# Will this change to a Trainium2 kernel pass its check?

The kernel runs 3 model parts in a row (gemma1b, dsv2, olmo1) on the 8 cores of one Trainium2 chip. It is written with Tile and Bass and kept as a source tree under src/, which a build step joins into one file. The check builds it, runs it in the instruction-level simulator with the race detector on, and compares the outputs with a reference. The source before the change passes.

## The change

~~~diff
--- a/src/common/stream.py
+++ b/src/common/stream.py
@@ -5,13 +5,22 @@
     def __init__(self, k, depth=16):
         self.k, self.depth, self.count = k, depth, 0
         self.ring = [k.tc.alloc_semaphore(f"stream{i}") for i in range(depth)]
-    def load(self, out, in_, after=(), run=None):
+        self.sums = [0] * depth
+        self.issued = []
+    def load(self, out, in_, after=(), run=None, ahead=None):
+        return self.pieces([(out, in_)], after, run, ahead)
+    def pieces(self, pairs, after=(), run=None, ahead=None):
         sp = self.k.sp
         sp.wait(after)
-        turn, slot = divmod(self.count, self.depth)
+        slot = self.count % self.depth
         self.count += 1
-        if turn:
-            sp.wait(Mark(self.ring[slot], 16 * turn))
-        sp.eng.dma_start(out=out, in_=in_, **({"max_dma_last_dim": run} if run else {})).then_inc(self.ring[slot], 16)
-        return Mark(self.ring[slot], 16 * (turn + 1))
+        if self.sums[slot]:
+            sp.wait(Mark(self.ring[slot], self.sums[slot]))
+        for out, in_ in pairs:
+            if ahead and len(self.issued) >= ahead:
+                sp.wait(self.issued[-ahead])
+            sp.eng.dma_start(out=out, in_=in_, **({"max_dma_last_dim": run} if run else {})).then_inc(self.ring[slot], 16)
+            self.sums[slot] += 16
+            self.issued.append(Mark(self.ring[slot], self.sums[slot]))
+        return self.issued[-1]
 
--- a/src/dsv2/inputs.py
+++ b/src/dsv2/inputs.py
@@ -12,13 +12,15 @@
     kv, raw = tiles(k.ins["dsv2_w_kv"], 0, 16), k.sb["d_wkv_raw"]
     k.m["d_wkv_raw"] = [k.stream.load(raw[:, :, 0:128], kv[:, :, bass.ds((k.sp_pid // 2) * 128, 128)], after),
                         k.stream.load(raw[:, :, 128:192], kv[:, :, 512:576])]
-def load_tiles(k, name, k0, k1, after=()):
+def load_tiles(k, name, k0, k1, after=(), ahead=None):
     out = {"w_q": "d_wq_raw", "w_lift": "d_lift", "w_o": "d_wo"}[name]
-    k.m.setdefault(("loaded", out), []).append(k.stream.load(k.sb[out][:, k0:k1, :], tiles(k.ins[f"dsv2_{name}"], k0, k1), after))
-def load_up(k, name, k0, after=()):
-    k1 = k0 + 4
-    out = k.sb[f"d_{name}"][:, FF * k0 : FF * k1].rearrange("p (k c) -> p k c", c=FF)
-    k.m.setdefault(f"d_{name}", []).append(k.stream.load(out, tiles(k.ins[f"dsv2_w_{name}"], k0, k1), after))
+    step = 4 if ahead else k1 - k0
+    pairs = [(k.sb[out][:, i : i + step, :], tiles(k.ins[f"dsv2_{name}"], i, i + step)) for i in range(k0, k1, step)]
+    k.m.setdefault(("loaded", out), []).append(k.stream.pieces(pairs, after, ahead=ahead))
+def load_up(k, name, after=(), ahead=None):
+    out = k.sb[f"d_{name}"][:, 0 : 16 * FF].rearrange("p (k c) -> p k c", c=FF)
+    src = tiles(k.ins[f"dsv2_w_{name}"], 0, 16)
+    k.m[f"d_{name}"] = k.stream.pieces([(out[:, i, :], src[:, i, :]) for i in range(16)], after, ahead=ahead)
 def pad(k, after):
     k.pool.wait(after)
     for name in ("d_gate", "d_up"):
@@ -27,9 +29,11 @@
     for rows in (slice(32, 64), slice(64, 128)):
         k.pool.wait(k.pool.last)
         k.m["d_down zeros"] = k.pool.done(k.nc.gpsimd.memset(k.sb["d_down"][rows, 5, :], 0.0))
-def load_down(k, hidden, after):
-    for j in hidden:
+def load_down(k, after, ahead=None):
+    pairs = []
+    for j in range(6):
         rows = 128 if j < 5 else HIDDEN[5][1]
-        src = k.ins["dsv2_w_down"][128 * j : 128 * j + rows, :]
-        k.m.setdefault("d_down", []).append(k.stream.load(k.sb["d_down"][0:rows, j, :], src, [after, k.m["folded"], k.m["d_down zeros"]], run=1024))
+        for cols in (slice(0, 1024), slice(1024, 2048)):
+            pairs.append((k.sb["d_down"][0:rows, j, cols], k.ins["dsv2_w_down"][128 * j : 128 * j + rows, cols]))
+    k.m["d_down"] = k.stream.pieces(pairs, [after, k.m["folded"], k.m["d_down zeros"]], run=1024, ahead=ahead)
 
--- a/src/phases/dsv2.py
+++ b/src/phases/dsv2.py
@@ -15,18 +15,11 @@
     lift.values(k, g, d)
     lift.scale_keys(k, g, 0, a)
     lift.scale_keys(k, g, 1, b)
-def stream_for_mlp(k, part):
-    if part == 0:
-        inputs.load_up(k, "gate", 0, [k.m["y", 0].ready, k.m["x1", 2], k.m["y_attn", 1]])
-        inputs.load_up(k, "gate", 4, k.m["y", 1].ready)
-        inputs.load_up(k, "gate", 8, k.m["yr", 1].ready)
-    elif part == 1:
-        inputs.load_tiles(k, "w_o", 0, 16, k.m["kvT", 0].ready)
-        for name, k0 in (("gate", 12), ("up", 0), ("up", 4), ("up", 8)):
-            inputs.load_up(k, name, k0)
-        inputs.load_up(k, "up", 12, k.m["d_mix", 0])
-    else:
-        inputs.load_down(k, range(6), k.m["xg", 0])
+def stream_for_mlp(k):
+    inputs.load_up(k, "gate", [k.m["x1", 2], k.m["y_attn", 1]], 3)
+    inputs.load_tiles(k, "w_o", 0, 16, ahead=2)
+    inputs.load_up(k, "up", ahead=3)
+    inputs.load_down(k, (), 2)
 def first_half(k):
     project.latents(k, 0, 4)
     late_end(k)
@@ -53,7 +46,6 @@
     attend.scores(k, 1, 0, 4)
     attend.scores(k, 1, 1, 5)
     out.send(k, 0, 2)
-    stream_for_mlp(k, 2)
     finish.spread_rows(k, 1)
     mlp.zero_rows(k)
     attend.softmax(k, 1, (4, 5))
@@ -66,8 +58,7 @@
     attend.mix(k, 1, 0, 0)
     attend.mix(k, 1, 1, 1)
 def dsv2_attention(k):
-    stream_for_mlp(k, 0)
+    stream_for_mlp(k)
     first_half(k)
-    stream_for_mlp(k, 1)
     second_half(k)
 
--- a/src/phases/mlp.py
+++ b/src/phases/mlp.py
@@ -1,4 +1,5 @@
 from src.common import act_tables
+from src.common.warm import warm
 from src.dsv2 import fold
 from src.dsv2 import inputs as d_inputs
 from src.gemma1b import attend, finish, inputs, mlp, out
@@ -45,10 +46,11 @@
         if n > 2:
             fold.fold_tile(k, "wq", n - 3)
     d_inputs.zero_down(k)
-    late(k, 0)
+    warm(k, 6, 6)
     finish.start(k, 0, 7)
     fold.fold_tile(k, "wq", 3)
     finish.end(k, 0, 4)
+    late(k, 0)
     late(k, 1)
     finish.send(k, 0, 5)
     fold.fold_tile(k, "wq", 4)
~~~

## Review

The change rewrites the stream ring, drops waits of the dsv2 weight loads and moves them earlier. What does src/phases/dsv2.py order before and after the loads, and which steps of first_half and second_half surround them?

~~~text
$ cat -n src/phases/dsv2.py | sed -n '1,75p'
1	from src.dsv2 import attend, inputs, lift, mlp, out, project
2	from src.gemma1b import finish
3	from src.gemma1b import mlp as g_mlp
4	from src.phases.mlp import gemma1b_down, late_end
5	def queries(k, g, banks):
6	    for part, bank in zip((2, 0, 1), banks):
7	        project.query_tile(k, g, part, bank)
8	    project.rotate_queries(k, g, banks[0])
9	def lift_half(k, g, banks):
10	    a, b, c, d = banks
11	    lift.latent_squares(k, g)
12	    lift.keys(k, g, 0, a)
13	    lift.keys(k, g, 1, b)
14	    lift.latent_scales(k, g, c)
15	    lift.values(k, g, d)
16	    lift.scale_keys(k, g, 0, a)
17	    lift.scale_keys(k, g, 1, b)
18	def stream_for_mlp(k, part):
19	    if part == 0:
20	        inputs.load_up(k, "gate", 0, [k.m["y", 0].ready, k.m["x1", 2], k.m["y_attn", 1]])
21	        inputs.load_up(k, "gate", 4, k.m["y", 1].ready)
22	        inputs.load_up(k, "gate", 8, k.m["yr", 1].ready)
23	    elif part == 1:
24	        inputs.load_tiles(k, "w_o", 0, 16, k.m["kvT", 0].ready)
25	        for name, k0 in (("gate", 12), ("up", 0), ("up", 4), ("up", 8)):
26	            inputs.load_up(k, name, k0)
27	        inputs.load_up(k, "up", 12, k.m["d_mix", 0])
28	    else:
29	        inputs.load_down(k, range(6), k.m["xg", 0])
30	def first_half(k):
31	    project.latents(k, 0, 4)
32	    late_end(k)
33	    project.rotate_keys(k, 0, 5)
34	    queries(k, 0, (5, 6, 7))
35	    g_mlp.late_product(k, 2)
36	    lift_half(k, 0, (4, 5, 2, 3))
37	    project.latents(k, 1, 0)
38	    attend.scores(k, 0, 0, 6)
39	    attend.scores(k, 0, 1, 7)
40	    attend.softmax(k, 0, (6, 7))
41	    project.rotate_keys(k, 1, 1)
42	    queries(k, 1, (5, 0, 1))
43	    attend.turn_probs(k, 0, 0, 2)
44	    attend.turn_probs(k, 0, 1, 3)
45	    attend.mix(k, 0, 0, 6)
46	    attend.mix(k, 0, 1, 7)
47	    finish.spread_rows(k, 0)
48	def second_half(k):
49	    gemma1b_down(k, 2)
50	    lift_half(k, 1, (4, 5, 0, 1))
51	    out.w_o(k, 0, 3)
52	    out.residual(k, 0, 3)
53	    attend.scores(k, 1, 0, 4)
54	    attend.scores(k, 1, 1, 5)
55	    out.send(k, 0, 2)
56	    stream_for_mlp(k, 2)
57	    finish.spread_rows(k, 1)
58	    mlp.zero_rows(k)
59	    attend.softmax(k, 1, (4, 5))
60	    finish.turn_all_rows(k, 0, (0, 1))
61	    finish.start(k, 2, 6)
62	    finish.turn_all_rows(k, 1, (2, 3))
63	    finish.end(k, 2, 7)
64	    attend.turn_probs(k, 1, 0, 2)
65	    attend.turn_probs(k, 1, 1, 3)
66	    attend.mix(k, 1, 0, 0)
67	    attend.mix(k, 1, 1, 1)
68	def dsv2_attention(k):
69	    stream_for_mlp(k, 0)
70	    first_half(k)
71	    stream_for_mlp(k, 1)
72	    second_half(k)
~~~

The old order put the gate loads from 0, 4 and 8 before first_half, w_o, the gate load from 12 and up after it, and down inside second_half at line 56; the new order puts all of them before first_half. Where are the tiles d_gate, d_up, d_down and d_wo placed in SBUF, and which lines allocate them?

~~~text
$ grep -rnE 'd_gate|d_up|d_down|d_wo|SBUF|addr|offset=|alias|overlay' src
src/olmo1/inputs.py:14:def load_wo(k, after):
src/main.py:23:    rows = k.rows = {name: nc.dram_tensor(f"rows_{name}", shape, BF, addr_space="Shared") for name, shape in shapes.items()}
src/gemma1b/inputs.py:38:def load_up(k, name, part, k0, k1, after=()):
src/gemma1b/inputs.py:42:def load_down(k, k0, k1, after=()):
src/phases/last.py:43:    inputs.load_wo(k, k.m["d_mix", 1].read)
src/phases/mlp.py:7:    inputs.load_up(k, "w_up", 1, 0, 9, k.m["hT", 0])
src/phases/mlp.py:10:    inputs.load_down(k, 0, 3)
src/phases/mlp.py:11:    inputs.load_down(k, 3, 7)
src/phases/attention.py:26:        inputs.load_up(k, "w_gate", 0, k0, k0 + 3)
src/phases/attention.py:29:        inputs.load_up(k, "w_up", 0, k0, k0 + 3)
src/phases/attention.py:120:    inputs.load_up(k, "w_up", 0, 6, 9, k.m["w parts", 0].ready)
src/phases/attention.py:121:    inputs.load_up(k, "w_gate", 1, 0, 9)
src/phases/dsv2.py:20:        inputs.load_up(k, "gate", 0, [k.m["y", 0].ready, k.m["x1", 2], k.m["y_attn", 1]])
src/phases/dsv2.py:21:        inputs.load_up(k, "gate", 4, k.m["y", 1].ready)
src/phases/dsv2.py:22:        inputs.load_up(k, "gate", 8, k.m["yr", 1].ready)
src/phases/dsv2.py:26:            inputs.load_up(k, name, k0)
src/phases/dsv2.py:27:        inputs.load_up(k, "up", 12, k.m["d_mix", 0])
src/phases/dsv2.py:29:        inputs.load_down(k, range(6), k.m["xg", 0])
src/common/arena.py:19:        self.tensors[name] = self.nc.alloc_sbuf_tensor_at(name, list(shape), dtype, offset=BASE + start + at)
src/dsv2/inputs.py:16:    out = {"w_q": "d_wq_raw", "w_lift": "d_lift", "w_o": "d_wo"}[name]
src/dsv2/inputs.py:18:def load_up(k, name, k0, after=()):
src/dsv2/inputs.py:24:    for name in ("d_gate", "d_up"):
src/dsv2/inputs.py:29:        k.m["d_down zeros"] = k.pool.done(k.nc.gpsimd.memset(k.sb["d_down"][rows, 5, :], 0.0))
src/dsv2/inputs.py:30:def load_down(k, hidden, after):
src/dsv2/inputs.py:34:        k.m.setdefault("d_down", []).append(k.stream.load(k.sb["d_down"][0:rows, j, :], src, [after, k.m["folded"], k.m["d_down zeros"]], run=1024))
src/dsv2/mlp.py:17:    return [_product(k, g, j, w, bank) for w, bank in zip(("d_gate", "d_up"), banks)]
src/dsv2/mlp.py:40:    k.pe.wait(k.m["d_down"], k.m["d_hid", g], k.banks.free[bank])
src/dsv2/mlp.py:44:            t = mm(k, y[:, s, :], sb["d_down"][:, j, 128 * m : 128 * m + 128], sb[f"d_hid{g}"][:, j, :], j == 0, j == 5, mark=j == 5)
src/dsv2/plan.py:5:    row("C", 0, ("d_wq", [128, 9, 384], BF), ("d_wkv", [128, 9, 192], BF), ("d_lift", [128, 4, 512], BF), ("d_wo", [128, 16, 256], BF),
src/dsv2/plan.py:6:        ("d_down", [128, 6, 2048], BF))
src/dsv2/plan.py:8:    assert at <= k.sb.at["d_down"] + 5 * 4096
src/dsv2/plan.py:9:    row("A", 0, ("d_gate", [128, 16 * FF + PAD], BF), ("d_up", [128, 16 * FF + PAD], BF))
src/dsv2/out.py:10:    k.pe.wait(k.m["d_mix", g], k.m["loaded", "d_wo"], k.banks.free[bank])
src/dsv2/out.py:13:            k.m["d_out", g] = mm(k, k.banks.acc(bank, 128, 128, 128 * m), sb["d_wo"][:, j, 128 * m : 128 * m + 128],
~~~

src/dsv2/plan.py lines 5 to 9 put d_wo and d_down in row C and d_gate, d_up in row A. Hazards to settle: overwritten tenants of A and C, the missing xg, kvT, d_mix and yr waits, ring counts, and blocked orders. Which other tensors are laid in these regions, and how large are they?

~~~text
$ grep -rnE 'row\(|place\(|^ +\(\"|\], (BF|F32|FP|F8)|^(FF|PAD|BASE|HIDDEN|SIZE|REGION)|def row|start =|self\.at|assert at| at = |Arena' src
src/olmo1/project.py:6:    temp = sb.tiny("o_rot_t", [128, 128], F32)
src/olmo1/project.py:10:    k.m["o_rot"] = stt(dve, sb.tiny("o_rot", [128, 128], BF)[:], k.c["swap128"], k.g["sin"], temp[:], ALU.mult, ALU.add)
src/olmo1/project.py:12:    k.m["ones_f"] = k.pool.done(k.nc.gpsimd.memset(sb.tiny("ones_f", [128, 1], F32)[:], 1.0))
src/olmo1/project.py:39:    scale = sb.tiny("o_scale", [128, 48], F32)
src/olmo1/plan.py:2:def place(k):
src/olmo1/plan.py:4:    row("B", 0, ("o_kT", [128, 96, 128], BF), ("o_w", [128, 3, 16, 256], BF))
src/olmo1/plan.py:5:    at = row("C", 0, ("o_v0", [128, 64, 128], BF), ("o_c", [128, 16, 48], BF), ("o_sq", [128, 16, 48], BF), ("o_mix", [128, 8, 2, 48], BF))
src/olmo1/plan.py:6:    assert at <= 22656
src/olmo1/plan.py:7:    row("A", 44160, ("y1T", [128, 8, 2, 48], BF))
src/olmo1/plan.py:8:    row("D", 46016, ("y1_first", [128, 2, 48], BF))
src/olmo1/plan.py:9:    row("D", 36864, ("o_v1", [128, 16, 128], BF))
src/olmo1/plan.py:10:    at = row("D", 46272, ("o_v2", [128, 16, 128], BF), ("o_wo", [128, 16, 256], BF))
src/olmo1/plan.py:11:    assert at == 58560
src/olmo1/plan.py:12:    at = row("D", 40960, ("o_e", [96, 128], F32), ("o_p", [96, 128], BF), ("o_pT", [128, 96], BF), ("o_qk", [128, 4, 48], BF),
src/olmo1/plan.py:13:             ("o_vT", [128, 96], F32), ("o_q", [128, 96], BF), ("o_qxk", [128, 96], F32))
src/olmo1/plan.py:14:    assert at <= 43712
src/olmo1/plan.py:15:    row("D", 25632, ("o_cg", [128, 16, 48], BF))
src/olmo1/plan.py:16:    row("D", 31232, ("o_s", [128, 96], F32))
src/olmo1/attend.py:19:    top, e_new, total, w = (sb.tiny(f"o_{n}", [PAIRS, 1], F32) for n in ("top", "e_new", "total", "w_new"))
src/olmo1/out.py:9:    y2 = sb.tiny("y2b", [128, 2, 48], BF)
src/olmo1/out.py:12:def rows(k, bank):
src/olmo1/out.py:13:    tok = k.sb.tiny("y2_tok", [48, 256], BF)
src/main.py:19:    gemma_plan.place(k)
src/main.py:20:    dsv2_plan.place(k)
src/main.py:21:    olmo1_plan.place(k)
src/gemma1b/config.py:7:HIDDEN = [(128 * j, min(128, FF - 128 * j)) for j in range(7)]
src/gemma1b/config.py:8:PAD = 128 * 7 - FF
src/gemma1b/inputs.py:20:def _by_row(k, name):
src/gemma1b/inputs.py:24:    batch.load(*_by_row(k, name))
src/gemma1b/inputs.py:27:    k.m[name] = k.stream.load(*_by_row(k, name), after)
src/gemma1b/turn_x.py:34:    k.m["pick"] = copy(k.dve, k.sb.tiny("pick", [128, 64], F32)[:], k.c["ident"][:, bass.ds(k.dve_pid % 2, 64, step=2)])
src/gemma1b/turn_x.py:38:        sb.tiny("x_ssq", [128, 3], F32)
src/gemma1b/turn_x.py:45:            sb.tiny(n, [128, 3], F32)
src/gemma1b/turn_x.py:61:        sb.tiny("q_ew", [128, 2], F32)
src/gemma1b/plan.py:4:def place(k):
src/gemma1b/plan.py:6:    row("A", 0, ("x_tok", [128, 3, 1152], BF), ("xT", [128, 9, 384], BF), ("w_k", [128, 9, 256], BF), ("w_v", [128, 9, 256], BF),
src/gemma1b/plan.py:7:        ("w_q", [128, 9, 256], BF), ("w_o", [128, 2, 1152], BF),
src/gemma1b/plan.py:8:        *((f"w_{way}{a}", [128 - 64 * a, 1152], BF) for way in ("src", "dst") for a in (0, 1)))
src/gemma1b/plan.py:9:    row("B", 0, ("w_gate", [128, KT * FF + PAD], BF), ("w_up", [128, KT * FF + PAD], BF), ("w_down", [128, 7, 1152], BF))
src/gemma1b/plan.py:10:    row("B", 24576, *((f"y0_side{g}", [128, KT, 128], BF) for g in (0, 1)))
(133 lines in all)
~~~

The list stopped at 40 of 133 lines: row A starts with x_tok, xT and the gemma weights, olmo1 puts o_v0 in row C, and the dsv2 rows were not reached. What are the tensors of rows A, C and D in src/gemma1b/plan.py, with offsets and sizes?

~~~text
$ grep -rnE 'row\("|^             |^        \*?\(|^ROW|^START|^BASE|^FF =|assert at|_plan|^[A-Z_, ]+ = ' src/gemma1b/plan.py
3:BLOCK = 8704
6:    row("A", 0, ("x_tok", [128, 3, 1152], BF), ("xT", [128, 9, 384], BF), ("w_k", [128, 9, 256], BF), ("w_v", [128, 9, 256], BF),
7:        ("w_q", [128, 9, 256], BF), ("w_o", [128, 2, 1152], BF),
8:        *((f"w_{way}{a}", [128 - 64 * a, 1152], BF) for way in ("src", "dst") for a in (0, 1)))
9:    row("B", 0, ("w_gate", [128, KT * FF + PAD], BF), ("w_up", [128, KT * FF + PAD], BF), ("w_down", [128, 7, 1152], BF))
10:    row("B", 24576, *((f"y0_side{g}", [128, KT, 128], BF) for g in (0, 1)))
11:    row("D", 43712, ("y0_rows0", [128, 1152], BF))
12:    row("D", 58560, ("y0_rows1", [128, 768], BF))
13:    row("D", 59840, ("pairs", [128, 64], BF), ("pairs8", [64, 32], BF))
15:    row("C", 22656, ("junk", [128, 3, 1152], BF), ("x48", [48, 1152], BF))
16:    at = row("D", 0, ("mask", [128, 2, 384], BF), ("cos", [128, 3, 128], BF), ("sin", [128, 3, 128], BF), ("head_gains", [1, 512], BF),
17:             ("ck", [128, 3, 256], F32), ("sk", [128, 3, 256], F32), ("cq", [128, 2, 256], F32), ("sq", [128, 2, 256], F32),
18:             ("kT", [128, 2, 384], BF), ("qT", [128, 2, 192], BF), ("v", [128, 3, 256], BF), ("t1", [128, 2, 256], F32),
19:             ("t2", [128, 2, 256], F32), ("kr", [128, 3, 256], BF), ("prob", [128, 2, 384], F32), ("probn", [128, 2, 384], BF),
20:             ("probT", [128, 3, 192], BF))
21:    at = row("D", at, ("mixT", [128, 2, 192], BF), ("cos_q", [128, 2, 128], BF), ("sin_q", [128, 2, 128], BF))
22:    assert at <= 32768
23:    at = row("D", 32768, ("xo", [128, KT, OWN], BF), ("x1", [128, KT, OWN], F32), ("nsq", [128, KT, OWN], BF), ("yg", [128, KT, OWN], F32))
25:        at = row("D", at, (f"h_src{g}", [128, KT, EACH], BF), (f"yr_src{g}", [128, KT + 2, EACH], BF))
26:    at = row("D", at, ("y0_tok", [16, 1152], BF))
27:    assert at <= 43712
29:        row("D", BLOCK * g + 4096, (f"y_src{g}", [128, 1152], BF), (f"y_dst{g}", [128, 1152], BF))
30:    row("D", BLOCK * 2, ("hT2", [128, 8, KT, EACH], BF), ("hid2", [128, 7, 128], BF), ("gate2", [128, 7, 128], BF))
31:    at = row("D", 43712, *((f"hT{g}", [128, 8, KT, EACH], BF) for g in (0, 1)), *((f"hid{g}", [128, 7, 128], BF) for g in (0, 1)),
32:             ("act1", [128, 2, 128], BF))
33:    assert at <= 58304
~~~

What do rows A, C and D hold in src/dsv2/plan.py, and at which offsets do they lie?

~~~text
$ cat -n src/dsv2/plan.py | sed -n '1,50p'
1	from src.common.kit import BF, F32
2	from src.dsv2.config import EACH, FF, GROUPS, PAD
3	def place(k):
4	    row = k.sb.row
5	    row("C", 0, ("d_wq", [128, 9, 384], BF), ("d_wkv", [128, 9, 192], BF), ("d_lift", [128, 4, 512], BF), ("d_wo", [128, 16, 256], BF),
6	        ("d_down", [128, 6, 2048], BF))
7	    at = row("C", 24704, ("d_wq_raw", [128, 16, 384], BF), ("d_wkv_raw", [128, 16, 192], BF))
8	    assert at <= k.sb.at["d_down"] + 5 * 4096
9	    row("A", 0, ("d_gate", [128, 16 * FF + PAD], BF), ("d_up", [128, 16 * FF + PAD], BF))
10	    at = row("D", 43712, *((f"yr{h}", [128, 8, 11, 16], BF) for h in (0, 1)),
11	             *((f"kvT{h}", [128, 512], BF) for h in (0, 1)), *((f"kv_src{h}", [128, 64], BF) for h in (0, 1)),
12	             *((f"k_raw{h}", [128, 128], BF) for h in (0, 1)))
13	    at = row("D", at, ("qn", [128, 2, 256], BF), ("q_raw", [128, 256], BF), ("q_rot", [128, 256], BF), ("d_t1", [128, 128], F32),
14	        ("d_t2", [128, 128], F32), ("d_cosT", [128, 256], BF), ("d_sinT", [128, 256], BF), ("d_mix_src", [128, 2, 128], BF),
15	        ("k_rot", [128, 256], BF), ("kn", [128, 2, 256], BF), ("fold", [128, 384], F32))
16	    assert k.sb.at["fold"] == 58304 and at <= 60096
17	    row("D", 56768, ("fold2", [128, 384], F32))
18	    row("D", 60096, ("x2", [128, 2, 256], F32))
19	    row("D", 0, ("lat_sq0", [128, 4, 128], BF), ("lat_r0", [128, 128], F32), ("d_prob0", [128, 2, 128], F32), ("d_probn0", [128, 2, 128], BF),
20	        ("d_probT0", [128, 2, 128], BF), ("d_v", [128, 2, 256], BF), ("d_mix0", [128, 8, 2, 128], BF))
21	    row("D", 8704, ("lat_sq1", [128, 4, 128], BF), ("lat_r1", [128, 128], F32), ("d_probn1", [128, 2, 256], BF), ("d_probT1", [128, 2, 256], BF))
22	    row("D", 13312, ("d_mix1", [128, 8, 2, 128], BF))
23	    row("D", 17408, ("xg1", [128, 8, 258], BF), ("d_prob1", [128, 2, 256], F32))
24	    row("D", 27136, ("xg0", [128, 8, 258], BF), ("xg_src", [128, 2, 258], BF))
25	    row("D", 2560, ("x2_sq", [128, 2, 256], BF))
26	    row("D", 0, ("r2", [128, 256], F32), ("d_a", [128, 6, EACH], BF))
27	    row("D", 3584, ("y1_tok", [128, 2, 256], BF), *((f"d_hid{g}", [128, 6, EACH], BF) for g in range(GROUPS)), ("y1b", [128, 2, 256], BF))
28	    row("D", 8704, *((f"d_y_src{g}", [128, 8, 2, EACH], BF) for g in range(GROUPS)))
29	    for g, place_ in enumerate((21536, 32768)):
30	        row("D", place_, (f"d_y_dst{g}", [128, 8, 2, EACH], BF))
~~~

Sizes: C has d_wq 6912, d_wkv 3456, d_lift 4096, d_wo 8192, so d_down spans 22656 to 47232 over d_wq_raw at 24704 and junk at 22656. The new ahead wait also targets a middle count of a ring semaphore. Which steps in src/phases/mlp.py finish folded, zero_down and late?

~~~text
$ cat -n src/phases/mlp.py | sed -n '1,80p'
1	from src.common import act_tables
2	from src.dsv2 import fold
3	from src.dsv2 import inputs as d_inputs
4	from src.gemma1b import attend, finish, inputs, mlp, out
5	UP = ((0, 2), (1, 3))
6	def stream_for_dsv2(k):
7	    inputs.load_up(k, "w_up", 1, 0, 9, k.m["hT", 0])
8	    d_inputs.load_kv(k)
9	    d_inputs.load_tiles(k, "w_lift", 0, 4)
10	    inputs.load_down(k, 0, 3)
11	    inputs.load_down(k, 3, 7)
12	    d_inputs.load_tiles(k, "w_q", 0, 16, [k.m["head scale", "q", 1], k.m["xo"]])
13	def gemma1b_down(k, g, banks=(0, 1, 2)):
14	    for c in range(3):
15	        mlp.down_part(k, g, c, banks[c], c == 1)
16	def beside_up(k, n):
17	    return {
18	        0: [lambda: attend.turn_probs(k, 1, 4), lambda: attend.mix(k, 1, 5)],
19	        1: [lambda: out.partial(k, 1, (6, 7, 5))],
20	        2: [lambda: fold.turn_tables(k, 4)],
21	        9: [lambda: out.late_residual(k, 0, 4, 5)],
22	        11: [lambda: out.late_residual(k, 1, 4, 5)],
23	        12: [lambda: out.late_residual(k, 2, 4, 5)],
24	        13: [lambda: out.late_residual(k, 3, 4, 5)],
25	    }.get(n, []) + {
26	        7: [lambda: fold.fold_tile(k, "wkv", 0), lambda: fold.fold_tile(k, "wkv", 1)],
27	        8: [lambda: fold.fold_tile(k, "wkv", 2), lambda: fold.fold_tile(k, "wkv", 3)],
28	        9: [lambda: fold.fold_tile(k, "wkv", 4), lambda: fold.fold_lift(k, 0)],
29	        10: [lambda: fold.fold_tile(k, "wkv", 5), lambda: fold.fold_lift(k, 1)],
30	        11: [lambda: fold.fold_tile(k, "wkv", 6), lambda: fold.fold_lift(k, 2)],
31	        12: [lambda: fold.fold_tile(k, "wkv", 7), lambda: fold.fold_lift(k, 3)],
32	        13: [lambda: fold.fold_tile(k, "wkv", 8)],
33	    }.get(n, [])
34	def late(k, j):
35	    mlp.late_tile(k, 2, j, UP[j % 2])
36	def gemma1b_mlp(k):
37	    for n, (g, j) in enumerate([(g, j) for js in (range(4), range(4, 7)) for g in (0, 1) for j in js]):
38	        mlp.up_tile(k, g, j, UP[j % 2])
39	        for step in beside_up(k, n):
40	            step()
41	    act_tables.use(k, "exp")
42	    d_inputs.pad(k, [k.m["x1", 2], k.m["y_attn", 1]])
43	    for n, bank in enumerate((4, 5, 6, 7, 4, 5)):
44	        mlp.down_part(k, n // 3, n % 3, bank, n % 3 == 1)
45	        if n > 2:
46	            fold.fold_tile(k, "wq", n - 3)
47	    d_inputs.zero_down(k)
48	    late(k, 0)
49	    finish.start(k, 0, 7)
50	    fold.fold_tile(k, "wq", 3)
51	    finish.end(k, 0, 4)
52	    late(k, 1)
53	    finish.send(k, 0, 5)
54	    fold.fold_tile(k, "wq", 4)
55	    late(k, 2)
56	    finish.start(k, 1, 6)
57	    fold.fold_tile(k, "wq", 5)
58	    finish.end(k, 1, 7)
59	    fold.fold_tile(k, "wq", 6)
60	    late(k, 3)
61	    finish.send(k, 1, 4)
62	    for j in (7, 8):
63	        fold.fold_tile(k, "wq", j)
64	def late_end(k):
65	    act_tables.use(k, "gelu")
66	    for j in (4, 5, 6):
67	        late(k, j)
68	    mlp.late_gelu(k, 2)
69	    act_tables.use(k, "exp")
~~~

src/phases/mlp.py lines 62 and 63 place the last wq folds, 7 and 8, ahead of dsv2_attention, and warm is new on bank 6, directly after zero_down. How does warm guard bank 6 and publish its release, where is folded set, and who waits for the d_ weight marks?

~~~text
$ grep -rnE 'warm|"folded"|zero_down|def (free|acc|take|wait|done)|banks\.(free|taken|held)\[[^]]*\] = |\bsp\.|"loaded"|m\[f?"d_|batch|k\.stream|eng\.dma_start|sync\b' src
src/olmo1/inputs.py:7:    k.m["keys", n] = k.stream.load(out, rows, after)
src/olmo1/inputs.py:10:    k.m["o_w", i] = [k.stream.load(k.sb["o_w"][:, i, k0 : k0 + 8], tiles(w, k0, k0 + 8), after) for k0 in (0, 8)]
src/olmo1/inputs.py:13:    k.m["o_v", part] = k.stream.load(out, _slots(k.ins["olmo1_v_past"], 16 * part, 16), after)
src/olmo1/inputs.py:15:    k.m["o_wo"] = k.stream.load(k.sb["o_wo"][:], tiles(k.ins["olmo1_w_o"], 0, 16), after)
src/olmo1/project.py:22:        c = k.banks.free[bank] = tt(k.dve, sb["o_c"][:, i, :], y[:, i, :], over_tiles(mean, 8), ALU.subtract)
src/olmo1/project.py:42:    k.m["o_scale"] = k.banks.free[bank] = rsqrt(k, scale[:], scale[:], var, 1.0, sb["eps"][:])
src/olmo1/project.py:48:    k.m["o_vT"] = k.banks.free[qkv_bank] = tt(dve, sb["o_vT"][:].rearrange("p (h b) -> p h b", h=2), qkv[:, 4:6, :], over_tiles(sb["o_scale"][:], 2), ALU.mult)
src/olmo1/project.py:55:    k.m["o_qxk"] = k.banks.free[bank] = tt(dve, sb["o_qxk"][:], sb["o_q"][:], rot[:, 96:192], ALU.mult)
src/olmo1/attend.py:11:    a = k.banks.free[s_bank] = copy(k.dve, sb["o_s"][:], k.banks.acc(s_bank, 128, PAIRS))
src/olmo1/attend.py:29:    k.banks.free[bank] = k.banks.free[new_bank] = a
src/olmo1/attend.py:42:    k.m["o_pT"] = k.banks.free[bank] = copy(k.dve, sb["o_pT"][:], k.banks.turn(bank, 128, PAIRS))
src/olmo1/attend.py:47:    k.m["o_new v"] = k.banks.free[new_bank] = tt(k.dve, sb["o_qxk"][:], sb["o_vT"][:], w, ALU.mult)
src/olmo1/attend.py:58:        a = k.banks.free[bank] = tt(k.dve, sb["o_q"][:], out, sb["o_qxk"][:], ALU.add)
src/olmo1/out.py:11:    k.m["y2b"] = k.banks.free[bank] = tt(k.dve, y2[:], out, sb["y1b"][:, :, 0:48], ALU.add)
src/olmo1/out.py:18:    a = k.banks.free[bank] = copy(k.dve, tok[:], k.banks.turn(bank, 48, 256))
src/olmo1/keys.py:10:    e = k.banks.free[bank] = act_copy(k, out, src) if on_act else copy(k.dve, out, src)
src/main.py:28:    store = lambda out, in_: nc.sync.dma_start(out=out, in_=in_, cond=k.sp_pid == 0, max_dma_last_dim=2304)
src/gemma1b/inputs.py:15:        batch = Batch(k, k.act, f"x{i}")
src/gemma1b/inputs.py:16:        batch.load(k.sb["x_tok"][:, i, :], x[:, i, :])
src/gemma1b/inputs.py:17:        k.m.setdefault("x", []).append(batch.mark())
src/gemma1b/inputs.py:19:    k.m["x"].append(k.stream.load(k.sb["x_tok"][:, 2, :], k.ins["gemma1b_x"][256:384, :]))
src/gemma1b/inputs.py:23:    batch = Batch(k, k.act, name)
src/gemma1b/inputs.py:24:    batch.load(*_by_row(k, name))
src/gemma1b/inputs.py:25:    k.m[name] = batch.mark()
src/gemma1b/inputs.py:27:    k.m[name] = k.stream.load(*_by_row(k, name), after)
src/gemma1b/inputs.py:29:    batch = Batch(k, k.act, "cos")
src/gemma1b/inputs.py:31:        batch.load(k.sb[name][:], k.ins[f"gemma1b_{name}"].rearrange("(i p) d -> p i d", p=128))
src/gemma1b/inputs.py:32:    k.m["cos"] = batch.mark()
src/gemma1b/inputs.py:35:    k.m["x48"] = [k.stream.load(x48[16 * g : 16 * g + 16, :], x[bass.ds(k.sp_pid * 16 + 128 * g, 16), :]) for g in range(GROUPS)]
src/gemma1b/inputs.py:37:    k.m["w_o"] = k.stream.load(k.sb["w_o"][:], tiles(k.ins["gemma1b_w_o"], 0, 2))
src/gemma1b/inputs.py:41:    k.m.setdefault((name, part), []).append(k.stream.load(out, tiles(k.ins[f"gemma1b_{name}"], k0, k1)[:, :, c0:c1], after))
src/gemma1b/inputs.py:45:        k.m.setdefault("w_down", []).append(k.stream.load(k.sb["w_down"][:, k0:full, :], tiles(down, k0, full), after))
src/gemma1b/inputs.py:47:        k.m.setdefault("w_down", []).append(k.stream.load(k.sb["w_down"][0:n, 6, :], down[768:864, :], after))
src/gemma1b/inputs.py:52:    batch = Batch(k, k.act, "gemma_gains")
src/gemma1b/inputs.py:54:        batch.load(k.sb["head_gains"][0:1, 256 * i : 256 * i + 256], k.ins[f"gemma1b_{name}"].rearrange("(a c) -> a c", a=1))
src/gemma1b/inputs.py:55:    k.m["g_n"] = batch.mark()
src/gemma1b/tables.py:13:    k.banks.free[bank] = e
src/gemma1b/mlp.py:13:            a = k.banks.free[bank] = activate(k, sb["act1"][0:size, slot, :], k.banks.acc(bank, size, 128), ACT.Gelu_apprx_tanh)
src/gemma1b/mlp.py:25:        k.m["late", g] = k.banks.free[bank] = copy(k.dve, out[0:size, j, :], k.banks.acc(bank, size, 128))
src/gemma1b/mlp.py:49:    e = k.banks.free[bank] = act_copy(k, src[:, cols], y) if on_act else copy(k.dve, src[:, cols], y)
(161 lines in all)
~~~

The 40 of 161 lines did not show warm, folded or the d_ marks; those stay open. The new intermediate wait, issued[-ahead] on a semaphore that later pieces also raise by 16, is the heaviest risk. What do the docs say on DMA completion order and on counts that several transfers can reach?

~~~text
$ grep -rnE '[Ss]emaphore race|race detector|(out of order|in order|same queue|FIFO|partial).*(DMA|dma|increment|complet|finish)|(DMA|dma|increment|complet).*(out of order|in order|same queue|FIFO|ambig|unordered)' docs
(library or docs, not printed)
~~~

docs/trainium-docs/engines/05-dma-engines.md, lines 425 and 427, says that, of descriptors sharing a queue on a single SDMA engine, the completion of a later one shows that an earlier one has finished reading but not writing, that nothing orders DMAs across the 16 engines, and that a DMA's data has landed once the full increment of its completion semaphore has arrived. Does the library's detector report a wait below the total while several transfers raise one semaphore, and in which file?

~~~text
$ grep -rnE '[Ss]emaphore ?[Rr]ace|SemRace|SEM_RACE|different increments|ambiguous|which increment|in[- ]flight.*(sem|increment)|(sem|increment).*in[- ]flight|other increment|subset of' lib/concourse
(library or docs, not printed)
~~~

The search pointed to lib/concourse/race_detector.pyi line 42, where the detector declares a semaphore race as its own kind of fault. How do the lines around it define the fault, and do they excuse transfers issued by one engine on the same queue?

~~~text
$ cat -n lib/concourse/race_detector.pyi | sed -n '1,80p'
(library or docs, not printed)
~~~

The stub names the fault class but excuses no shared queue; so the stub lines do not decide it. The warm and folded questions are still open, as is the d_wo range 14464 to 22656. Which lines in src/ define warm, folded and Mark?

~~~text
$ grep -rnE 'def warm|warm\(|import warm|warm|\["folded"\]|"folded"|class Mark|def wait|def spin' src
src/phases/last.py:2:from src.common.warm import warm
src/phases/last.py:79:    warm(k, 3, 4)
src/phases/attention.py:2:from src.common.warm import warm
src/phases/attention.py:36:    warm(k, 8, 5)
src/phases/attention.py:61:    warm(k, 4, 6)
src/phases/attention.py:77:    warm(k, 4, 3)
src/phases/attention.py:81:    warm(k, 2, 2)
src/phases/attention.py:115:    warm(k, 4, 2)
src/common/warm.py:2:def warm(k, n, bank):
src/common/lanes.py:1:class Mark:
src/common/lanes.py:14:    def wait(self, *marks):
src/dsv2/inputs.py:34:        k.m.setdefault("d_down", []).append(k.stream.load(k.sb["d_down"][0:rows, j, :], src, [after, k.m["folded"], k.m["d_down zeros"]], run=1024))
src/dsv2/fold.py:15:        k.act.wait(ready, k.m.get(("folded", room)))
src/dsv2/fold.py:22:    k.m["folded"] = k.m["folded", room] = k.m[f"d_{what}"] = a
src/dsv2/fold.py:44:    k.m["folded", "fold"] = t
~~~

src/dsv2/fold.py line 22 sets folded anew per fold, and warm is defined in src/common/warm.py line 2, whose guard was not shown. With the xg wait gone, folded protects d_wq_raw against d_down. Which engines read the raw tile in each fold, and does the last fold's mark order all earlier ones?

~~~text
$ cat -n src/dsv2/fold.py | sed -n '1,60p'
1	from src.common.kit import ACT, ALU, BF
2	from src.common.ops import activate, copy, stt, ts, turn
3	def _pairs(out, src, temp):
4	    if out.shape[1] == 192:
5	        return [(out, src, temp)]
6	    by_head = lambda a: a.rearrange("p (h c) -> p h c", h=2)
7	    return [(by_head(out[:, 0:256]), by_head(src)[:, :, 0:128], by_head(temp)[:, :, 0:128]),
8	            (by_head(out[:, 256:384]), by_head(src)[:, :, 128:192], by_head(temp)[:, :, 128:192])]
9	def fold_tile(k, what, j):
10	    sb, dve, g, room = k.sb, k.dve, k.g["d_a"], ("fold", "fold2")[j % 2]
11	    dest, raw, n = sb[f"d_{what}"], sb[f"d_{what}_raw"], {"wkv": 192, "wq": 384}[what]
12	    temp, ready = sb[room][:, 0:n], [k.m.get(f"d_{what}_raw"), k.m.get(("loaded", f"d_{what}_raw")), k.m["gains"]]
13	    dve.wait(ready)
14	    if j < 7:
15	        k.act.wait(ready, k.m.get(("folded", room)))
16	        dve.wait(activate(k, temp, raw[:, j + 9, :], ACT.Copy, scale=g[:, j + 9 : j + 10]))
17	    for out, src, t in _pairs(dest[:, j, :], raw[:, j, :], temp):
18	        if j < 7:
19	            a = stt(dve, out, src, g[:, j : j + 1], t, ALU.mult, ALU.add)
20	        else:
21	            a = ts(dve, out, src, g[:, j : j + 1], ALU.mult)
22	    k.m["folded"] = k.m["folded", room] = k.m[f"d_{what}"] = a
23	def fold_lift(k, j):
24	    k.act.wait(k.m["loaded", "d_lift"], k.m["gains"])
25	    k.m["d_lift"] = activate(k, k.sb["d_lift"][:, j, :], k.sb["d_lift"][:, j, :], ACT.Copy, scale=k.g["d_c"][:, j : j + 1])
26	def _wide(k):
27	    return k.sb["fold"][:].bitcast(BF)[:, 0:512].rearrange("p (a b c d) -> p a b c d", a=2, b=2, c=4)
28	def spread_tables(k):
29	    k.pool.wait(k.m["dsv2_small"])
30	    for at, name in enumerate(("cos", "sin")):
31	        for i in (0, 1):
32	            k.m["wide"] = copy(k.pool, _wide(k)[:, at, i], k.sb[f"d_{name}"][:, i, :].unsqueeze(1).to_broadcast([128, 4, 32]))
33	def turn_tables(k, bank):
34	    wide = _wide(k)
35	    k.pe.wait(k.m["wide"], k.banks.free[bank])
36	    for at in (0, 1):
37	        for i in (0, 1):
38	            src = wide[:, at, i].rearrange("p a b -> p (a b)")
39	            t = turn(k, k.banks.turn(bank, 128, 128, 256 * at + 128 * i), src, k.c["ident"], mark=i == 1)
40	    k.act.wait(t)
41	    from_psum = lambda name, at: k.act.done(k.nc.scalar.copy(k.sb[name][:], k.banks.turn(bank, 128, 256, at)))
42	    from_psum("d_cosT", 0)
43	    k.m["d_tables"] = k.banks.free[bank] = from_psum("d_sinT", 256)
44	    k.m["folded", "fold"] = t
~~~

src/dsv2/fold.py lines 9 to 22 answer that both engines read: activate reads raw row j+9 and dve waits for it, and the last fold runs on dve, so folded covers the earlier folds. The bodies of warm and of the detector were not shown. Does the check report the shared ring count as a semaphore race, or another fault?

## Verdict

1. The change puts all gate, w_o, up and down loads before first_half. pieces() raises one ring semaphore by 16 for each piece, and issued[-ahead] waits on middle values.
2. d_down (C, 22656 to 47232) covers d_wq_raw (24704 to 36992). The xg wait is gone, but folded stays; src/dsv2/fold.py lines 13 to 22 put each ACT read before a dve step, so the last dve fold covers them. This hazard is closed.
3. src/phases/mlp.py lines 62 and 63 put the last folds ahead of dsv2_attention, so that wait needs nothing later; no cycle was seen.
4. d_wo (C, 14464 to 22656) lost its kvT wait, and gate its y and yr waits. In src/olmo1/plan.py line 5, o_v0, o_c, o_sq and o_mix of the later part olmo1 also reach into this range of C; row A's old readers were not opened. This is open, likely harmless. The body of warm on bank 6 is open too.
5. Weightiest: before, each use of a slot raised it once, and its next use waited for the full count. Now, with ahead=3, gate pieces 0, 1 and 2 are in flight on one slot when SP waits for base+16 before piece 3. Pieces 1 and 2 can supply these increments while piece 0 is unfinished. docs/trainium-docs/engines/05-dma-engines.md lines 425 and 427 give no order in which the writes of such DMAs finish. With ahead=2 the same holds for w_o and down. The detector's rule was not shown beyond the SemaphoreRace class, but it likely reports this wait.

Forecast: semaphore race.

## The check

~~~text
tile_stack_gemma1b_dsv2_olmo1.py: 47 modules, 1891 lines
E   concourse.bass_interp.WorkerRaceCondition: Worker process crashed during simulation: 1 (exit code 1), 3 (exit code 1), 4 (exit code 1), 5 (exit code 1), 6 (exit code 1), 7 (exit code 1), 8 (exit code 1)
E   Worker 1 raised bass_rust.SemaphoreRace: SP (I-1695) waits for semaphore $111 stream5 >= 32, which can be met by SP (I-1689) (incremented it to 32) and also by SP (I-1693) (incremented it to 64): on hardware the wait may pass after either.
E   (The other workers' errors are in this exception's `raised`, and on stderr.)
1 failed
~~~

## Finding the cause

The check reports a SemaphoreRace: the SP wait for stream5 at 32 can be met by I-1689 or I-1693. A patch would give each piece its own slot and return several marks. Does the wait in src/common/lanes.py accept nested lists, and how does it drop repeated waits?

~~~text
$ cat -n src/common/lanes.py | sed -n '1,60p'
1	class Mark:
2	    def __init__(self, sem, value):
3	        self.sem, self.value = sem, value
4	class Lane:
5	    def __init__(self, tc, eng, name):
6	        self.eng, self.name = eng, name
7	        self.sem = tc.alloc_semaphore(f"lane_{name}")
8	        self.count, self.seen = 0, {}
9	    def done(self, inst):
10	        inst.then_inc(self.sem, 1)
11	        self.count += 1
12	        self.last = Mark(self.sem, self.count)
13	        return self.last
14	    def wait(self, *marks):
15	        want = {}
16	        for m in flat(marks):
17	            if m.value > max(want.get(id(m.sem), (0,))[0], self.seen.get(id(m.sem), 0)):
18	                want[id(m.sem)] = (m.value, m.sem)
19	        for key, (value, sem) in want.items():
20	            self.eng.wait_ge(sem, value)
21	            self.seen[key] = value
22	def flat(marks):
23	    for m in marks:
24	        if m is None:
25	            continue
26	        if isinstance(m, (list, tuple)):
27	            yield from flat(m)
28	        else:
29	            yield m
~~~

The run message leaves the body of the new warm step open. Does src/common/warm.py wait for its bank and publish its own release, so that warm(k, 6, 6) in src/phases/mlp.py cannot strike a live product?

~~~text
$ cat -n src/common/warm.py | sed -n '1,30p'
1	from src.common.ops import mm
2	def warm(k, n, bank):
3	    k.pe.wait(k.m["ones"], k.banks.free[bank])
4	    ones = k.sb["ones"][:]
5	    for _ in range(n):
6	        t = mm(k, k.banks.acc(bank, 128, 512), ones, ones.unsqueeze(1).to_broadcast([128, 4, 128]), True, True, mark=_ == n - 1)
7	    k.banks.free[bank] = t
~~~

The run message names stream5 alone. Which lines under src/ use the marks d_gate, d_up, d_down and d_wo, the issued list, and the result of stream.pieces, so that lists of marks fit there?

~~~text
$ grep -rnE 'k\.m\[(f?"d_(\{|gate|up|down)|"loaded")|k\.m\[w\]|\.issued|\.sums|\.pieces|k\.m\.get\(' src
src/gemma1b/mlp.py:12:            k.act.wait(t, k.m.get(("act1 free", slot)))
src/gemma1b/qkv.py:38:    k.act.wait(k.m["proj", what, i], k.m.get("junk"))
src/gemma1b/qkv.py:47:    dve.wait(k.m["head scale", what, i], k.m["table", what] if what == "k" else k.m["table", what, i], k.m.get(("t free", slot)))
src/gemma1b/qkv.py:53:    pool.wait(a, k.m.get(("kr free", room)))
src/common/stream.py:8:        self.sums = [0] * depth
src/common/stream.py:9:        self.issued = []
src/common/stream.py:11:        return self.pieces([(out, in_)], after, run, ahead)
src/common/stream.py:17:        if self.sums[slot]:
src/common/stream.py:18:            sp.wait(Mark(self.ring[slot], self.sums[slot]))
src/common/stream.py:20:            if ahead and len(self.issued) >= ahead:
src/common/stream.py:21:                sp.wait(self.issued[-ahead])
src/common/stream.py:23:            self.sums[slot] += 16
src/common/stream.py:24:            self.issued.append(Mark(self.ring[slot], self.sums[slot]))
src/common/stream.py:25:        return self.issued[-1]
src/dsv2/inputs.py:19:    k.m.setdefault(("loaded", out), []).append(k.stream.pieces(pairs, after, ahead=ahead))
src/dsv2/inputs.py:23:    k.m[f"d_{name}"] = k.stream.pieces([(out[:, i, :], src[:, i, :]) for i in range(16)], after, ahead=ahead)
src/dsv2/inputs.py:31:        k.m["d_down zeros"] = k.pool.done(k.nc.gpsimd.memset(k.sb["d_down"][rows, 5, :], 0.0))
src/dsv2/inputs.py:38:    k.m["d_down"] = k.stream.pieces(pairs, [after, k.m["folded"], k.m["d_down zeros"]], run=1024, ahead=ahead)
src/dsv2/mlp.py:6:    k.pe.wait(k.m["d_pad"], k.m[w], k.m["xg", g], k.banks.free[bank])
src/dsv2/mlp.py:21:        k.dve.wait(t, k.m["r2", g], k.m.get(("d_hid", 0)) if g else None, k.m["d_zeros"])
src/dsv2/mlp.py:40:    k.pe.wait(k.m["d_down"], k.m["d_hid", g], k.banks.free[bank])
src/dsv2/project.py:42:    dve.wait(t, k.m["d_tables"], k.m.get("d_t free"))
src/dsv2/fold.py:12:    temp, ready = sb[room][:, 0:n], [k.m.get(f"d_{what}_raw"), k.m.get(("loaded", f"d_{what}_raw")), k.m["gains"]]
src/dsv2/fold.py:15:        k.act.wait(ready, k.m.get(("folded", room)))
src/dsv2/fold.py:22:    k.m["folded"] = k.m["folded", room] = k.m[f"d_{what}"] = a
src/dsv2/fold.py:24:    k.act.wait(k.m["loaded", "d_lift"], k.m["gains"])
src/dsv2/out.py:10:    k.pe.wait(k.m["d_mix", g], k.m["loaded", "d_wo"], k.banks.free[bank])
~~~

The run message says nothing of row A, where the y and yr waits were dropped. Which lines of src/gemma1b read xT, w_o, w_src, w_dst or the other first tenants of row A?

~~~text
$ grep -rnE 'w_(src|dst)|"w_o"|"x_tok"|"xT"|w_\{way\}|w_\{|"y_attn"|"x1", ?2|"x1", g' src/gemma1b
src/gemma1b/inputs.py:16:        batch.load(k.sb["x_tok"][:, i, :], x[:, i, :])
src/gemma1b/inputs.py:19:    k.m["x"].append(k.stream.load(k.sb["x_tok"][:, 2, :], k.ins["gemma1b_x"][256:384, :]))
src/gemma1b/inputs.py:37:    k.m["w_o"] = k.stream.load(k.sb["w_o"][:], tiles(k.ins["gemma1b_w_o"], 0, 2))
src/gemma1b/turn_x.py:12:        t = turn(k, k.banks.turn(b, 128, 128, 128 * i), k.sb["x_tok"][:, i, bass.ds(kt, 128, step=KT)], k.c["ident"], mark=i == 1)
src/gemma1b/turn_x.py:13:    out, src, gain = k.sb["xT"][:, kt, 0:256], k.banks.turn(b, 128, 256), k.g["g_a"][:, kt : kt + 1]
src/gemma1b/turn_x.py:18:    k.m.setdefault("xT", []).append(e)
src/gemma1b/turn_x.py:24:        k.m["rest", n] = turn(k, k.banks.turn(bank, 128, 128, 128 * (kt - 4 * n)), k.sb["x_tok"][:, 2, bass.ds(kt, 128, step=KT)],
src/gemma1b/turn_x.py:30:        e = activate(k, k.sb["xT"][:, kt, 256:384], src, ACT.Copy, scale=gain)
src/gemma1b/turn_x.py:40:    k.m["x_ssq", i] = activate(k, sb["junk"][:, i, :], sb["x_tok"][:, i, :], ACT.Square, accum=sb["x_ssq"][:, i : i + 1])
src/gemma1b/plan.py:6:    row("A", 0, ("x_tok", [128, 3, 1152], BF), ("xT", [128, 9, 384], BF), ("w_k", [128, 9, 256], BF), ("w_v", [128, 9, 256], BF),
src/gemma1b/plan.py:7:        ("w_q", [128, 9, 256], BF), ("w_o", [128, 2, 1152], BF),
src/gemma1b/plan.py:8:        *((f"w_{way}{a}", [128 - 64 * a, 1152], BF) for way in ("src", "dst") for a in (0, 1)))
src/gemma1b/qkv.py:7:    w, n = k.sb[f"w_{what}"][:, kt, :], _rows(what, i)
src/gemma1b/qkv.py:9:        x = k.sb["xT"][:, kt, bass.ds(k.pe_parity + 256 * i, n, step=2)]
src/gemma1b/qkv.py:11:        x = k.sb["xT"][:, kt, 128 * i : 128 * i + 128]
src/gemma1b/qkv.py:14:    k.pe.wait(k.m["xT"][kt], k.m["w_k"], [k.banks.free[BANK["k", i]] for i in range(2)])
src/gemma1b/qkv.py:19:    k.pe.wait(k.m["xT rest" if late else "xT"], k.m[f"w_{what}"], k.banks.free[BANK[what, i]])
src/gemma1b/out.py:7:    sb, n, src = k.sb, ROWS[a], k.sb[f"w_src{a}"]
src/gemma1b/out.py:8:    k.pe.wait(k.m["mixT", a], k.m["w_o"])
src/gemma1b/out.py:14:            t = mm(k, y, sb["mixT"][:, half, 128 * a : 128 * a + n], sb["w_o"][:, half, cols], half == 0, half == 1, mark=half == 1)
src/gemma1b/out.py:19:    k.m["w parts", a] = k.exchange.scatter(sb[f"w_dst{a}"][:], src[:], "R (S q) c -> S (R q) c", after=parts)
src/gemma1b/out.py:25:        t = mm(k, out[:, m], k.sb[f"w_dst{a}"][:, 128 * m : 128 * m + 128], k.sb["heads8" if a else "heads16"][:], True, True, mark=m == KT - 1)
src/gemma1b/out.py:26:    k.m["y_attn", a] = t
src/gemma1b/out.py:48:    sq = [squares(k, y[:, i], k.m["y_attn", a], _natural(sb["nsq"][:, :, cols], count)[:, i]) for i in range(count)]
src/gemma1b/out.py:64:    b = k.m["x1", g] = tt(k.dve, sb["x1"][:, :, t], yg, sb["xo"][:, :, t], ALU.add)
src/gemma1b/out.py:69:    k.m["x1 sq", g] = squares(k, k.sb["x1"][:, :, own(g)], k.m["x1", g], norm_room(k, g)[0])
~~~

src/common/lanes.py lines 22 to 29 answer that nested lists are accepted, and lines 17 and 18 drop counts already seen; src/common/warm.py lines 3 and 7 guard and free bank 6. In src/gemma1b/out.py, lines 25 and 26 make y_attn follow the w_dst reads. Does a ring slot for each piece clear the stream5 race?

The message names SP I-1695, which waits for stream5 >= 32 while I-1689 raised it to 32 and I-1693 to 64. src/common/stream.py picks the slot once in pieces(), so all pieces of a call raise one ring semaphore at line 22. With ahead=3, line 21 waits on issued[-3]: before a fourth piece SP waits for the first one's count, with the second and third already issued. Their increments land in no fixed order, so that count can be reached before the first piece has landed. The 16 in 32 is the slot's earlier total. The old load raised a slot once and waited for its whole count before the next use. The change's shared slot together with its wait at line 21 set it off.

~~~diff
--- a/src/common/stream.py
+++ b/src/common/stream.py
@@ -8,19 +8,19 @@
         self.sums = [0] * depth
         self.issued = []
     def load(self, out, in_, after=(), run=None, ahead=None):
-        return self.pieces([(out, in_)], after, run, ahead)
+        return self.pieces([(out, in_)], after, run, ahead)[-1]
     def pieces(self, pairs, after=(), run=None, ahead=None):
         sp = self.k.sp
         sp.wait(after)
-        slot = self.count % self.depth
-        self.count += 1
-        if self.sums[slot]:
-            sp.wait(Mark(self.ring[slot], self.sums[slot]))
         for out, in_ in pairs:
+            slot = self.count % self.depth
+            self.count += 1
+            if self.sums[slot]:
+                sp.wait(Mark(self.ring[slot], self.sums[slot]))
             if ahead and len(self.issued) >= ahead:
                 sp.wait(self.issued[-ahead])
             sp.eng.dma_start(out=out, in_=in_, **({"max_dma_last_dim": run} if run else {})).then_inc(self.ring[slot], 16)
             self.sums[slot] += 16
             self.issued.append(Mark(self.ring[slot], self.sums[slot]))
-        return self.issued[-1]
+        return self.issued[-min(len(pairs), ahead or len(pairs)):]
 
~~~

The check likely passes. Each piece raises its own slot once, and a slot is reused after its full count. At most ahead pieces are in flight, so the last ahead marks of a call cover all its pieces, and readers flatten the returned list. The window and the early loads stay.

~~~text
tile_stack_gemma1b_dsv2_olmo1.py: 47 modules, 1891 lines
E   concourse.bass_interp.WorkerRaceCondition: Worker process crashed during simulation: 1 (exit code 1), 2 (exit code 1), 3 (exit code 1), 4 (exit code 1), 5 (exit code 1), 6 (exit code 1), 7 (exit code 1), 8 (exit code 1)
E   Worker 1 raised bass_rust.RaceCondition: Single-core race (core 0)
E   WRITE(timed_kernel/d_up_169) without proper synchronization with prior op READ(timed_kernel/w_src1_101) that updates read4 to 16, but this WRITE only waited on read4 >= 0. The prior op reads the source of core 0's remote-DMA group 4: 6 of 8 directions arrived; core 0 semaphore 144: arrival value 2, this WRITE is ordered after 16; core 3 semaphore 144: arrival value 12, this WRITE is ordered after 0; core 4 semaphore 144: arrival value 12, this WRITE is ordered after 0; core 1 semaphore 144: arrival value 12, this WRITE is ordered after 0; core 6 semaphore 144: arrival value 12, this WRITE is ordered after 0; core 2 semaphore 144: arrival value 12, this WRITE is ordered after 0 (semaphore values counted in increments since the start of the program). The current op is SDMA packets on HWDGE queue of SP (qSPDynamicHW) engines 0,1,2,3,4,5,6,7,8,9,10,11,12,13,14,15 (#50 on engine 0).
E   Prior Instruction I-954 :  PL RemoteDMABroadcastHostgenTriggerAnt wait:S[lane_act]>=56 out=[dt.bfloat16@timed_kernel/w_dst1_103_set:[[1152, 64], [1, 1152]]] in=[dt.bfloat16@timed_kernel/w_src1_101_set:[[1152, 64], [1, 1152]]] contiguous_bytes=2304 remote_sem=144 remote_sem_name=arrived4 local_sem_update=SyncUpdate(sync_type='semaphore', id=145, ant_name='read4', update_mode='sem-add-imm', update_value=16, update_reg=None) src_stride_d=2097152 src_stride_i=262144 src_stride_j=0 dst_stride_s=2097152 dst_stride_i=262144 dst_stride_j=0 dim_i=8 dim_j=1 dst_shared=False cce=0 cce_dtype=0 replica_group_size=8 port_peer_only=False  layer=timed_kernel
E   Current Instruction I-1759 :  SP DMACopy wait:S[stream15]>=48 out=[dt.bfloat16@timed_kernel/d_up_169_set+6156:[[11028, 128], [1, 684]]] in=[dt.bfloat16@dsv2_w_up_set+787968:[[684, 128], [1, 684]]] queue=qSPDynamicHW mode=Copy oob_is_err=True cce_op=AluOpType.bypass single_packet=False ant_dge_precooked=True  update:S[stream2]+=16 layer=timed_kernel
E   Prior READ AP: PhysicalAccessPattern(ap=[[1152, 8], [1, 1152]], offset=0, dtype=dt.bfloat16, dynamic_ap_info=None, memref='timed_kernel/w_src1_101', memsetref='timed_kernel/w_src1_101_set', shape_register=None, bass_ap=None)
E   Current WRITE AP: PhysicalAccessPattern(ap=[[11028, 128], [1, 684]], offset=6156, dtype=dt.bfloat16, dynamic_ap_info=None, memref='timed_kernel/d_up_169', memsetref='timed_kernel/d_up_169_set', shape_register=None, bass_ap=None)
E   Shadow view of prior READ:608
E   Shadow view of current WRITE:937
E   Prior Instruction Traceback:
E     File "test_sim_stack_gemma1b_dsv2_olmo1.py", line 1161, in test_tile_stack_gemma1b_dsv2_olmo1
E       _rtest()
E     File "test_sim_stack_gemma1b_dsv2_olmo1.py", line 867, in test_tile_stack_gemma1b_dsv2_olmo1
E       _ret = tile_stack_gemma1b_dsv2_olmo1_kernel(tc, ins, outs)
E     File "src/main.py:26, in tile_stack_gemma1b_dsv2_olmo1_kernel
E       schedule__run(k)
E     File "src/schedule.py:5, in schedule__run
E       phases_mlp__gemma1b_mlp(k)
E     File "src/phases/mlp.py:41, in phases_mlp__gemma1b_mlp
E       step()
E     File "src/phases/mlp.py:20, in <lambda>
E     File "src/gemma1b/out.py:19, in gemma1b_out__partial
E       k.m["w parts", a] = k.exchange.scatter(sb[f"w_dst{a}"][:], src[:], "R (S q) c -> S (R q) c", after=parts)
E     File "src/common/exchange.py:28, in scatter
E       return self._send(after, out, in_, rearrange=word)
E     File "src/common/exchange.py:13, in _send
E       trigger = pool.eng.remote_dma_broadcast_einops(out, in_, remote_sem=arrived, local_sem=read, **word)
E     File "concourse/bass.py", line 830, in remote_dma_broadcast_einops
E   Current Instruction Traceback:
E     File "test_sim_stack_gemma1b_dsv2_olmo1.py", line 1161, in test_tile_stack_gemma1b_dsv2_olmo1
E       _rtest()
E     File "test_sim_stack_gemma1b_dsv2_olmo1.py", line 867, in test_tile_stack_gemma1b_dsv2_olmo1
E       _ret = tile_stack_gemma1b_dsv2_olmo1_kernel(tc, ins, outs)
E     File "src/main.py:26, in tile_stack_gemma1b_dsv2_olmo1_kernel
E       schedule__run(k)
E     File "src/schedule.py:6, in schedule__run
E       phases_dsv2__dsv2_attention(k)
E     File "src/phases/dsv2.py:61, in phases_dsv2__dsv2_attention
E       phases_dsv2__stream_for_mlp(k)
...
E     File "src/common/stream.py:22, in pieces
E       sp.eng.dma_start(out=out, in_=in_, **({"max_dma_last_dim": run} if run else {})).then_inc(self.ring[slot], 16)
E   caused by RuntimeError: in instruction I-1759: OpDebugInfo(OpDebugInfoData { op_name: None, tensorizer_id: None, filename: Some("tile_stack_gemma1b_dsv2_olmo1.py"), lineno: Some(157), bass_funcname: Some("common_stream__Stream.pieces"), kernel_name: Some("test_tile_stack_gemma1b_dsv2_olmo1:timed_kernel"), 
E   (The other workers' errors are in this exception's `raised`, and on stderr.)
1 failed
~~~

The ring fault is gone from the report; the answer is now a data race of d_up with w_src1, whose broadcast I-954 raises read4 to 16. What do scatter and _send in src/common/exchange.py return, and which mark states that the source bytes of both partial sends were read?

~~~text
$ cat -n src/common/exchange.py | sed -n '1,60p'
1	from concourse import mybir
2	from src.common.lanes import Mark
3	F32 = mybir.dt.float32
4	class Exchange:
5	    def __init__(self, k):
6	        self.k, self.sends = k, 0
7	        self.all_read = []
8	    def _send(self, after, out, in_, **word):
9	        pool = self.k.pool
10	        pool.wait(after)
11	        n, self.sends = self.sends, self.sends + 1
12	        arrived, read = self.k.tc.alloc_semaphore(f"arrived{n}"), self.k.tc.alloc_semaphore(f"read{n}")
13	        trigger = pool.eng.remote_dma_broadcast_einops(out, in_, remote_sem=arrived, local_sem=read, **word)
14	        mark = Mark(arrived, trigger.ins.remote_sem_inc())
15	        mark.read = Mark(read, pool.eng.remote_dma_broadcast_local_sem_inc)
16	        mark.ready = after
17	        self.all_read.append(mark.read)
18	        return mark
19	    def prime(self):
20	        sb = self.k.sb
21	        if "prime_src" not in sb.tensors:
22	            self.k.m["prime_src"] = self.k.pool.done(self.k.nc.gpsimd.memset(sb.tiny("prime_src", [128, 2], F32)[:], 0.0))
23	        landing = sb.tiny(f"prime{self.sends}", [128, 8, 2], F32)
24	        self.all_read.append(self.gather(landing[:], sb["prime_src"][:], "R p c -> S p R c", after=[self.k.m["prime_src"]]))
25	    def gather(self, out, in_, word=None, after=()):
26	        return self._send(after, out, in_, repeat=word or "R p f -> S R p f")
27	    def scatter(self, out, in_, word, after=()):
28	        return self._send(after, out, in_, rearrange=word)
~~~

Which lines under src/ name a read mark or the w parts sends, so that the missing order for w_src1 can be told from orders that other loads already have?

~~~text
$ grep -rnE '\.read\b|"w parts"|exchange\.(scatter|all|gather|send)' src
src/olmo1/project.py:14:    k.m["y1T"] = k.exchange.gather(k.sb["y1T"][:].rearrange("p r m t -> p r (m t)"), k.sb["y1_first"][:].rearrange("p m t -> p (m t)"), "R p f -> S p R f",
src/olmo1/attend.py:59:        k.m["o_mix"] = k.exchange.gather(sb["o_mix"][:].rearrange("p r h b -> p r (h b)"), sb["o_q"][:], "R p f -> S p R f", after=[a])
src/olmo1/out.py:19:    k.m["rows", "y2"] = k.exchange.gather(k.rows["y2"][:, :, :], tok[:], "R p c -> S p R c", after=[a])
src/gemma1b/mlp.py:53:        k.m["y", g] = k.exchange.scatter(sb[f"y_dst{g}"][:], src[:], "R (S t) c -> S (R t) c", after=[k.m["y part", g, i] for i in range(3)])
src/gemma1b/finish.py:26:    k.m["yr", g] = k.exchange.gather(sb[f"yr{g}"].bitcast(I32)[:].rearrange("p r a b -> p r (a b)"), src.bitcast(I32)[:].rearrange("p a b -> p (a b)"),
src/gemma1b/finish.py:52:    k.m["rows", "y0_2"] = k.exchange.gather(k.rows["y0_2"][:, :, :], sb["y0_tok"][:], after=done)
src/gemma1b/finish.py:53:    k.m["y0 read"] = k.m["rows", "y0_2"].read
src/gemma1b/out.py:19:    k.m["w parts", a] = k.exchange.scatter(sb[f"w_dst{a}"][:], src[:], "R (S q) c -> S (R q) c", after=parts)
src/gemma1b/out.py:21:    k.pe.wait(k.m["w parts", a], k.m["heads16"], k.m["heads8"], k.banks.free[bank])
src/gemma1b/out.py:75:    k.m["hT", g] = k.exchange.gather(k.sb[f"hT{g}"][:], k.sb[f"h_src{g}"][:], "R p k t -> S p R k t", after=[k.m["h", g], *after])
src/phases/last.py:43:    inputs.load_wo(k, k.m["d_mix", 1].read)
src/phases/last.py:84:    k.pool.wait(k.exchange.all_read)
src/phases/attention.py:120:    inputs.load_up(k, "w_up", 0, 6, 9, k.m["w parts", 0].ready)
src/schedule.py:11:    k.pool.wait(k.exchange.all_read)
src/common/exchange.py:15:        mark.read = Mark(read, pool.eng.remote_dma_broadcast_local_sem_inc)
src/common/exchange.py:17:        self.all_read.append(mark.read)
src/dsv2/mlp.py:51:        k.m["d_y", g, i] = k.exchange.scatter(dst[:, :, i, :], src[:, :, i, :], "R p S t -> S p R t", after=[k.m["d_y part", g, i, 0], e])
src/dsv2/mlp.py:54:        k.m["d_y", g, 0] = k.m["d_y", g, 1] = k.exchange.scatter(dst[:], src[:], "R p S i t -> S p R i t", after=[*parts, k.m["d_mix", 1]])
src/dsv2/project.py:19:    k.m["kvT", g] = k.exchange.gather(sb[f"kvT{g}"][:].rearrange("p (r t) -> p r t", r=8), sb[f"kv_src{g}"][:], "R p t -> S p R t", after=[e])
src/dsv2/rows.py:10:    k.m["rows", name] = k.exchange.gather(k.rows[name][:, :, :], sb["y1_tok"][:, tile, at], "R p c -> S p R c", after=[e])
src/dsv2/attend.py:13:    k.act.wait(k.m["y", 2].read if g else None)
src/dsv2/attend.py:29:    k.act.wait(t, k.m["d_mix", 0].read if g else None)
src/dsv2/attend.py:32:        k.m["d_mix", g] = k.exchange.gather(sb[f"d_mix{g}"][:], sb["d_mix_src"][:], "R p h t -> S p R h t", after=[e, k.m["y0b", 2] if g else None])
src/dsv2/out.py:35:    k.m["xg", g] = k.exchange.gather(sb[f"xg{g}"].bitcast(I32)[:], sb["xg_src"].bitcast(I32)[:, g, :], "R p c -> S p R c", after=[a, k.m["xg_src", g], *before])
~~~

src/common/exchange.py lines 15 to 18 answer that scatter returns a mark whose read part states local source reads are finished, and src/gemma1b/out.py line 19 stores it under w parts for each a. Does making the up load wait for both read marks clear the race of d_up with w_src?

The message names the SP write I-1759 into d_up and the prior read of w_src1 by the broadcast I-954, with read4 awaited at 0 of 16. In src/gemma1b/plan.py row A puts w_src0 and w_src1 behind 27648 + 4608 = 32256 bytes, inside d_up. That tile lies behind d_gate, and each of the two is 16 * 684 + 84 = 10944 + 84 = 11028 elements, or 22056 bytes, long. The old stream_for_mlp loaded up after first_half, behind the y, yr and kvT waits. The new src/phases/dsv2.py keeps x1 and y_attn, which follow arrivals in this core's w_dst, not the reads of its own w_src for the other cores. src/gemma1b/out.py line 19 stores these sends; no wait on their read marks is on the way to the up load. Dropping the later waits set this off.

~~~diff
--- a/src/phases/dsv2.py
+++ b/src/phases/dsv2.py
@@ -18,7 +18,7 @@
 def stream_for_mlp(k):
     inputs.load_up(k, "gate", [k.m["x1", 2], k.m["y_attn", 1]], 3)
     inputs.load_tiles(k, "w_o", 0, 16, ahead=2)
-    inputs.load_up(k, "up", ahead=3)
+    inputs.load_up(k, "up", [k.m["w parts", a].read for a in (0, 1)], 3)
     inputs.load_down(k, (), 2)
 def first_half(k):
     project.latents(k, 0, 4)
~~~

The check likely passes: SP issues the up pieces after read marks of both partial sends, at 16 each for this core, so the w_src bytes are free. The gate and w_o loads stay early. A further dropped order, such as one for d_down, remains a smaller risk.

~~~text
tile_stack_gemma1b_dsv2_olmo1.py: 47 modules, 1891 lines
Relative error of output 0 in the simulator: 5.175e-03
Relative error of output 1 in the simulator: 6.809e-03
Relative error of output 2 in the simulator: 7.753e-03
1 passed
~~~

The fix was run again with one part left out at a time (lines of the changed kernel):
- src/common/stream.py:11: not needed, the check passes without it.
- src/common/stream.py:15: not needed, the check passes without it.
- src/common/stream.py:20: needed; without it: E   concourse.bass_interp.WorkerRaceCondition: Worker process crashed during simulation: 1 (exit code 1), 2 (exit code 1), 4 (exit code 1), 5 (exit code 1), 7 (exit code 1), 8 (exit code 1)
- src/common/stream.py:25: not needed, the check passes without it.
- src/phases/dsv2.py:21: needed; without it: E   concourse.bass_interp.WorkerRaceCondition: Worker process crashed during simulation: 1 (exit code 1), 2 (exit code 1), 3 (exit code 1), 4 (exit code 1), 5 (exit code 1), 6 (exit code 1), 7 (exit c

What is left of the fix, which passes:

~~~diff
--- a/src/common/stream.py
+++ b/src/common/stream.py
@@ -17,6 +17,10 @@
         if self.sums[slot]:
             sp.wait(Mark(self.ring[slot], self.sums[slot]))
         for out, in_ in pairs:
+            slot = self.count % self.depth
+            self.count += 1
+            if self.sums[slot]:
+                sp.wait(Mark(self.ring[slot], self.sums[slot]))
             if ahead and len(self.issued) >= ahead:
                 sp.wait(self.issued[-ahead])
             sp.eng.dma_start(out=out, in_=in_, **({"max_dma_last_dim": run} if run else {})).then_inc(self.ring[slot], 16)
--- a/src/phases/dsv2.py
+++ b/src/phases/dsv2.py
@@ -18,7 +18,7 @@
 def stream_for_mlp(k):
     inputs.load_up(k, "gate", [k.m["x1", 2], k.m["y_attn", 1]], 3)
     inputs.load_tiles(k, "w_o", 0, 16, ahead=2)
-    inputs.load_up(k, "up", ahead=3)
+    inputs.load_up(k, "up", [k.m["w parts", a].read for a in (0, 1)], 3)
     inputs.load_down(k, (), 2)
 def first_half(k):
     project.latents(k, 0, 4)
~~~

## Why

In src/common/stream.py the change let all pieces of one call raise one ring semaphore, while SP waited on issued[-ahead], a middle count. The first run reported a SemaphoreRace: stream5 >= 32 could be met by I-1689 or I-1693. With a slot per piece, a RaceCondition followed: SP's early write to d_up was not ordered after broadcast I-954's read of w_src1. Waiting for the read marks of both "w parts" sends let the check pass; whether both are needed is not isolated.

The first try mended the ring alone and left the dropped row A waits, held likely harmless, unsettled: the kept y_attn follows reads of w_dst, not that broadcast's read.

In these runs, a wait for a count that later, already issued loads could also reach failed, while raising each ring slot once between waits for its full count held.

Read before the verdict: src/phases/dsv2.py:1-75, src/dsv2/plan.py:1-50, src/phases/mlp.py:1-80, lib/concourse/race_detector.pyi:1-80, src/dsv2/fold.py:1-60.
